# Will this change to a Trainium2 kernel pass its check?

The kernel runs 3 model parts in a row (whispe, codegen350, persimmon) on the 8 cores of one Trainium2 chip. It is written with Tile and Bass and kept as a source tree under src/, which a build step joins into one file. The check builds it, runs it in the instruction-level simulator with the race detector on, and compares the outputs with a reference. The source before the change passes.

## The change

~~~diff
--- a/src/common/arena.py
+++ b/src/common/arena.py
@@ -19,7 +19,7 @@
 B2, END_B2 = lay(
     END_A,
     ("turn_q", [128, 2, 256], BF), ("turn_1", [128, 2, 256], F32), ("turn_2", [128, 2, 256], F32), ("turn_v", [128, 256], BF),
-    ("h3", [128, 16, 256], BF), ("relu3", [128, 4, 256], F32), ("bd3", [1, 2048], BF), ("land3", [128, 4, 8, 128], BF),
+    ("h3", [128, 16, 256], BF), ("relu3", [128, 4, 256], F32), ("bd3", [1, 2048], BF),
 )
 C, END_C = lay(
     END_B,
@@ -37,7 +37,7 @@
     ("vecq", [128, 256], BF), ("spread", [128, 128], BF), ("tableq", [128, 4, 256], BF),
     ("cos", [128, 512], BF), ("sin", [128, 512], BF), ("rcos", [128, 4, 16], BF), ("rsin", [128, 4, 16], BF),
     ("stat1", [128, 6, 2, 6], F32), ("mv1", [128, 6, 2], F32), ("rstd1", [128, 6], F32),
-    ("qn", [128, 768], BF), ("kn", [128, 768], BF), ("qa", [65, 2, 768], BF), ("ka", [65, 2, 768], BF), ("v", [128, 6, 128], BF),
+    ("qn", [128, 768], BF), ("kn", [128, 768], BF), ("qa", [128, 2, 768], BF), ("ka", [128, 2, 768], BF), ("v", [128, 6, 128], BF),
     ("mcol", [128, 2, 4], BF), ("pT", [128, 4, 2, 256], BF), ("lnsum", [128, 256], F32), ("rsum", [128, 256], F32),
     ("mixT", [128, 5, 256], BF), ("mixg", [128, 3, 8, 32], BF), ("xq", [128, 3, 256], BF), ("z", [128, 3, 256], F32),
     ("stat", [128, 6, 6], F32), ("mv", [128, 6, 2], F32), ("var", [128, 6], F32), ("rstd", [128, 6], F32),
--- a/src/common/consts.py
+++ b/src/common/consts.py
@@ -1,4 +1,4 @@
-from src.common.kit import ALU, AX, BF, row, rows_of
+from src.common.kit import ALU, AX, BF, F32, row, rows_of
 def units(K):
     nc, m = K.nc, K.mem
     nc.gpsimd.memset(m.ident[:], 1.0)
@@ -20,6 +20,8 @@
     pairs, unit = (t[:].rearrange("k (i e) -> k i e", e=2) for t in (m.swap, m.ident))
     nc.vector.tensor_scalar(out=pairs[:, :, 0], in0=unit[:, :, 1], scalar1=-1.0, scalar2=None, op0=ALU.mult)
     nc.vector.tensor_copy(out=pairs[:, :, 1], in_=unit[:, :, 0])
+    for t, eng in ((m.ka, nc.gpsimd), (m.qa, nc.vector)):
+        eng.memset(t[64:128].rearrange("p h t -> p (h t)").bitcast(F32), 0.0)
     nc.gpsimd.memset(m.ka[64:65, :, :], 1.0)
     for a in range(4):
         rows = rows_of(a)
--- a/src/common/sems.py
+++ b/src/common/sems.py
@@ -11,7 +11,7 @@
     rq sw t2 r1 rr vt vtt ve
     gn gna re sq
     f3 y3
-    sent sent_p0 sent_p1 got0 got1 fin
+    sent sent_p0 sent_p1 got0 got1 got2 last fin
 """.split()
 REMOTE = """
     hello
--- a/src/main.py
+++ b/src/main.py
@@ -19,5 +19,7 @@
         K = Kit(tc, ins, outs, Arena(nc, stack), Sems(tc))
         K.y0 = nc.dram_tensor("y0_rows", [768, 1024], BF, addr_space="Shared")
         K.y1 = nc.dram_tensor("y1_rows", [512, 1024], BF, addr_space="Shared")
+        K.y2 = nc.dram_tensor("y2_rows", [256, 1536], BF, addr_space="Shared")
+        K.y2b = nc.dram_tensor("y2_last", [256, 512], BF, addr_space="Shared")
         layers(K)
 
--- a/src/persimmon/ffn.py
+++ b/src/persimmon/ffn.py
@@ -26,13 +26,17 @@
         K.dve.wait_ge(S.dn, 20)
     split = r.rearrange("q (s T p) -> q s T p", T=2, s=8)
     K.dve.tensor_tensor(out=halves_first(hid(K)[:, m, :]), in0=split, in1=split, op=ALU.mult).then_inc(S.sq, 1)
+def down_first(K, n, T):
+    if (n, T) == (0, 0):
+        K.pe.wait_ge(K.sem.sq, 8)
+        for k in range(8):
+            K.pe.wait_ge(*landed(K, load(f"wd{k}")))
+    ffn.down(K, BLOCK, n, T, terms(K)[:4], stop=False)
+def terms(K):
+    return [(hid(K)[:, k, :], K.mem.wd3[:, k, :]) for k in range(8)]
 def down(K, n, T):
     S, mem = K.sem, K.mem
-    if (n, T) == (0, 0):
-        K.pe.wait_ge(S.sq, 8)
-        for k in range(8):
-            K.pe.wait_ge(*landed(K, load(f"wd{k}")))
-    ffn.down(K, BLOCK, n, T, [(hid(K)[:, k, :], mem.wd3[:, k, :]) for k in range(8)])
+    ffn.down(K, BLOCK, n, T, terms(K)[4:], start=False)
     part = mem.part[:].rearrange("p T a c -> p T (a c)")
     sent = [(S.sent_p0, 96), (S.sent_p1, 64)] if n == 0 else []
     cols = slice(512 * n, 512 * n + 512)
--- a/src/persimmon/loads.py
+++ b/src/persimmon/loads.py
@@ -1,14 +1,12 @@
-from src.common.exchange import HERE
 from src.common.kit import row
 def loads(K):
     S, m, w = K.sem, K.mem, lambda n: K.ins["persimmon_" + n]
     wu = w("w_up").rearrange("(f j p u) n -> p (f j) u n", f=2, j=4, u=2)
     wd = w("w_down").rearrange("(k p) n -> p k n", p=128)
     up = m.wu3[:].rearrange("p (g u) n -> p g u n", u=2)
-    out = {0: (S.r_h[1], HERE), 3: (S.r_h[2], HERE), 6: (S.r_p[0][1], HERE)}
     return [
-        *[(up[:, g], wu[:, g], *([(S.r_h[0], HERE)] if g == 6 else [])) for g in range(8)],
-        *[(m.wd3[:, k], wd[:, k], (S.q, 9) if k < 6 else (S.zp, 3), *([out[k]] if k in out else [])) for k in range(8)],
+        *[(up[:, g], wu[:, g]) for g in range(8)],
+        *[(m.wd3[:, k], wd[:, k], (S.q, 9) if k < 6 else (S.zp, 3)) for k in range(8)],
         (m.bd3[:], row(w("b_down")), (S.up, 12)),
     ]
 
--- a/src/persimmon/out.py
+++ b/src/persimmon/out.py
@@ -1,7 +1,7 @@
-from src.common.exchange import HERE, gather
+from src.common.exchange import HERE, place_rows
 from src.common.kit import quarter, rows_of
 from src.common.stream import landed
-from src.persimmon.config import load
+from src.persimmon.config import PIECES, load
 from src.persimmon.ffn import landing
 from src.persimmon.norm import ROWS
 def add(K, n):
@@ -26,9 +26,6 @@
     K.act.copy(out=m.y3[:, n, :], in_=out).then_inc(S.y3, 1)
 def send(K, n):
     K.pool.wait_ge(K.sem.y3, n + 1)
-    gather(K, K.mem.land3[:, n], K.mem.y3[:, n, :], K.sem.r_z[n])
-def store(K, n):
-    rows = K.outs[2].rearrange("(r t) (n j c) -> n j t r c", r=8, n=4, j=4)
-    for j in range(4):
-        K.sp.dma_start(out=rows[n, j], in_=K.mem.land3[rows_of(j), n])
+    dst = K.y2b[:, :] if n == PIECES - 1 else K.y2[:, 512 * n : 512 * n + 512]
+    place_rows(K, dst, K.mem.y3[:, n, :], K.sem.r_z[n])
 
--- a/src/schedule.py
+++ b/src/schedule.py
@@ -6,7 +6,7 @@
 from src.codegen350 import qkv as qkv2
 from src.codegen350 import tables
 from src.common import attention, consts, exchange, quadnorm, stream, vectors
-from src.common.exchange import HERE, SENT, SHARED
+from src.common.exchange import SENT, SHARED
 from src.persimmon import config as third
 from src.persimmon import ffn as ffn3
 from src.persimmon import loads as loads3
@@ -55,6 +55,8 @@
     K.pe.wait_ge(K.sem.hevv, 4)
     for T in range(2):
         attention.score_half(K, A, 0, 0, T)
+        K.pe.wait_ge(K.sem.tq4, 2)
+        consts.warm(K, 24, 6)
     vectors.later_vectors(K)
     attention.maxima_row(K, A, 0, 0)
     tables.turn(K)
@@ -81,12 +83,12 @@
                 quadnorm.turn(K, 0, 0)
             if b and k == 4:
                 oproj.project(K, b - 1)
+        if b < 2:
+            attention.maxima_row(K, A, b + 1, b + 1)
         attention.values(K, A, b, b, 5)
         if b == 0:
             exchange.wait_hello(K)
         oproj.deal_mix(K, b)
-        if b < 2:
-            attention.maxima_row(K, A, b + 1, b + 1)
     quadnorm.combine(K, 1)
 def whispe_ffn(K):
     oproj.finish(K, 1)
@@ -188,10 +190,11 @@
             out2.send(K, 0)
     for n in range(4):
         for T in range(2):
+            ffn3.down_first(K, n, T)
+            if n and T:
+                out3.add(K, n - 1)
+                out3.send(K, n - 1)
             ffn3.down(K, n, T)
-        if n:
-            out3.add(K, n - 1)
-            out3.send(K, n - 1)
     out3.add(K, 3)
     out3.send(K, 3)
 def finish(K):
@@ -202,19 +205,22 @@
     K.pool.wait_ge(S.sent, 23 * SENT)
     K.pool.wait_ge(S.sent_p0, 6 * SENT)
     K.pool.wait_ge(S.sent_p1, 4 * SENT)
-    for n in range(4):
-        K.act.wait_ge(S.r_z[n], HERE)
+    for n in range(3):
+        K.dve.wait_ge(S.r_z[n], SHARED)
+    K.dve.nop().then_inc(S.got2, 1)
+    K.act.wait_ge(S.r_z[3], SHARED)
+    K.act.nop().then_inc(S.last, 1)
     K.pool.nop().then_inc(S.fin, 1)
     K.act.nop().then_inc(S.fin, 1)
 def weights(K):
     stream.stream(K, 0, loads1.first_loads(K))
     stream.stream(K, first.load("wo0"), loads1.loads(K))
     stream.stream(K, second.load("wq"), loads2.loads(K), depth=4)
-    stream.stream(K, third.load("wu0"), loads3.loads(K), depth=2)
+    stream.stream(K, third.load("wu0"), loads3.loads(K), depth=4)
 def layers(K):
     S, m = K.sem, K.mem
     prelude(K)
-    done = {(S.got0, 1): [K.y0[:, :]], (S.got1, 1): [K.y1[:, :]], (S.fin, 2): [*(t[:] for t in m.placed), m.psum[:]]}
+    done = {(S.got0, 1): [K.y0[:, :]], (S.got1, 1): [K.y1[:, :]], (S.got2, 1): [K.y2[:, :]], (S.last, 1): [K.y2b[:, :]], (S.fin, 2): [*(t[:] for t in m.placed), m.psum[:]]}
     with K.tc.tile_critical(name="layers", done=done):
         weights(K)
         whispe_heads(K)
@@ -225,6 +231,6 @@
         finish(K)
     K.sp.dma_start(out=K.outs[0][:, :], in_=K.y0[:, :])
     K.sp.dma_start(out=K.outs[1][:, :], in_=K.y1[:, :])
-    for n in range(4):
-        out3.store(K, n)
+    K.sp.dma_start(out=K.outs[2][:, 0:1536], in_=K.y2[:, :])
+    K.sp.dma_start(out=K.outs[2][:, 1536:2048], in_=K.y2b[:, :])
 
~~~

## Review

The change touches the arena, constants, semaphores, weight loads, output sends and the schedule. What order do the instructions take in src/schedule.py before the change, from the prelude on?

~~~text
$ cat -n src/schedule.py | sed -n '20,99p'
20	def prelude(K):
21	    consts.vectors(K)
22	    consts.units(K)
23	    consts.masks(K)
24	    consts.first_columns(K)
25	def whispe_heads(K):
26	    A = first.HEADS
27	    K.act.preload_act_table_set("natural_log_exp_and_others")
28	    consts.warm(K, 44, 6)
29	    stats(K, 0)
30	    for i in (0, 1):
31	        norm_in.normalize(K, i)
32	        norm_in.turn(K, i)
33	    consts.warm(K, 12, 6)
34	    stats(K, 1)
35	    norm_in.gain(K, 0)
36	    for i in (2, 3):
37	        norm_in.normalize(K, i)
38	        norm_in.turn(K, i)
39	    stats(K, 2)
40	    qkv.project(K, 0)
41	    norm_in.gain(K, 1)
42	    keep(K, 0)
43	    for i in (4, 5):
44	        norm_in.normalize(K, i)
45	        norm_in.turn(K, i)
46	    qkv.project(K, 1)
47	    norm_in.gain(K, 2)
48	    keep(K, 1)
49	    qkv.project(K, 2)
50	    keep(K, 2)
51	    exchange.hello(K)
52	    tables.widen(K)
53	    vectors.quad_tables(K)
54	    K.pe.wait_ge(K.sem.hev, 20)
55	    K.pe.wait_ge(K.sem.hevv, 4)
56	    for T in range(2):
57	        attention.score_half(K, A, 0, 0, T)
58	    vectors.later_vectors(K)
59	    attention.maxima_row(K, A, 0, 0)
60	    tables.turn(K)
61	    K.pe.wait_ge(K.sem.aug, 12)
62	def stats(K, b):
63	    for i in (2 * b, 2 * b + 1):
64	        norm_in.stats(K, i)
65	def keep(K, b):
66	    for x in range(3):
67	        qkv.keep(K, b, x)
68	def whispe_rounds(K):
69	    A = first.HEADS
70	    for b in range(3):
71	        for k in range(6):
72	            attention.piece(K, A, b, b, k)
73	            if k:
74	                attention.values(K, A, b, b, k - 1)
75	            if b < 2 and k in (1, 3):
76	                attention.score_half(K, A, b + 1, b + 1, k // 2)
77	            if b == 2 and k == 0:
78	                quadnorm.combine(K, 0)
79	                oproj.finish(K, 0)
80	            if b == 2 and k == 3:
81	                quadnorm.turn(K, 0, 0)
82	            if b and k == 4:
83	                oproj.project(K, b - 1)
84	        attention.values(K, A, b, b, 5)
85	        if b == 0:
86	            exchange.wait_hello(K)
87	        oproj.deal_mix(K, b)
88	        if b < 2:
89	            attention.maxima_row(K, A, b + 1, b + 1)
90	    quadnorm.combine(K, 1)
91	def whispe_ffn(K):
92	    oproj.finish(K, 1)
93	    quadnorm.turn(K, 1, 1)
94	    for m in range(4):
95	        ffn1.up(K, 0, m)
96	    oproj.project(K, 2)
97	    ffn1.down_first(K, 0)
98	    quadnorm.combine(K, 2)
99	    oproj.finish(K, 2)
~~~

Lines 54 to 61 of src/schedule.py show the score halves before vectors.later_vectors, tables.turn and a wait on aug. The change adds a wait on tq4 at 2 inside that loop. In which function of src/common/vectors.py do the tq4 increments lie, and is it called before or after the new wait at lines 53 to 58 of the schedule?

~~~text
$ cat -n src/common/vectors.py | sed -n '1,19p'
1	from src.common.kit import BF, rows_of
2	def quad_tables(K):
3	    S, m = K.sem, K.mem
4	    K.pe.wait_ge(S.qe, 9)
5	    for a in range(4):
6	        K.pe.matmul(m.bank(4 + a)[:, 0:256], lhsT=m.spread[rows_of(a)][0:4], rhs=m.vecq[rows_of(a)][0:4], start=True, stop=True).then_inc(S.tp4, 1)
7	    for a in (0, 2):
8	        K.act.wait_ge(S.tp4, a + 2)
9	        K.act.copy(out=m.tableq[:, a : a + 2, :], in_=m.bank(4 + a, 2).rearrange("p (a c) -> p a c", a=2)[:, :, 0:256]).then_inc(S.tq4, 1)
10	def later_vectors(K):
11	    S, m = K.sem, K.mem
12	    out = m.bank(7).bitcast(BF)
13	    K.pe.wait_ge(S.tq4, 2)
14	    for v in range(4):
15	        part = m.vecb[:, v:256:2] if v < 2 else m.vecb[:, 128 * (v - 2) : 128 * (v - 1)]
16	        ins = K.pe.transpose(out[:, 32 * v : 32 * v + 24], part, m.ident[0:24, 0:24])
17	    ins.then_inc(S.col, 1)
18	    K.dve.wait_ge(S.col, 1)
19	    K.dve.tensor_copy(out=m.colb[:], in_=out[:, 0:128].rearrange("p (v r) -> p v r", v=4)[:, :, 0:24]).then_inc(S.colv, 1)
~~~

Lines 7 to 9 show both tq4 increments in quad_tables, called at line 53 of the schedule ahead of the new wait at 2. Which bank does consts.warm write, and what do its arguments mean?

~~~text
$ cat -n src/common/consts.py | sed -n '1,58p'
1	from src.common.kit import ALU, AX, BF, row, rows_of
2	def units(K):
3	    nc, m = K.nc, K.mem
4	    nc.gpsimd.memset(m.ident[:], 1.0)
5	    nc.gpsimd.affine_select(out=m.ident[:], in_=m.ident[:], pattern=[[-1, 128]], compare_op=ALU.is_equal, fill=0.0, base=0, channel_multiplier=1)
6	    nc.vector.memset(m.ones[:], 1.0)
7	    nc.vector.memset(m.half[:], -0.5)
8	    nc.vector.memset(m.sel[:], 0.0)
9	    nc.vector.tensor_reduce(out=m.s16[:], in_=m.ident[:].rearrange("k (r p) -> k p r", r=8), axis=AX.X, op=ALU.add)
10	    for T in range(2):
11	        nc.vector.tensor_copy(out=m.sel[:, T, 16 * T : 16 * T + 16], in_=m.s16[:])
12	    nc.vector.tensor_reduce(out=m.s32[:], in_=m.ident[:].rearrange("k (j t) -> k t j", j=4), axis=AX.X, op=ALU.add)
13	    for j in range(4):
14	        nc.vector.tensor_scalar(out=m.quad[:, j, :], in0=m.s32[:], scalar1=0.25, scalar2=None, op0=ALU.mult)
15	def masks(K):
16	    nc, m = K.nc, K.mem
17	    for mask, sign in ((m.mask_qk, 1), (m.mask_kq, -1)):
18	        nc.gpsimd.memset(mask[:], 0.0)
19	        nc.gpsimd.affine_select(out=mask[:], in_=mask[:], pattern=[[-sign, 128]], compare_op=ALU.is_ge, fill=-1e30, base=0, channel_multiplier=sign)
20	    pairs, unit = (t[:].rearrange("k (i e) -> k i e", e=2) for t in (m.swap, m.ident))
21	    nc.vector.tensor_scalar(out=pairs[:, :, 0], in0=unit[:, :, 1], scalar1=-1.0, scalar2=None, op0=ALU.mult)
22	    nc.vector.tensor_copy(out=pairs[:, :, 1], in_=unit[:, :, 0])
23	    nc.gpsimd.memset(m.ka[64:65, :, :], 1.0)
24	    for a in range(4):
25	        rows = rows_of(a)
26	        unit = m.ident[rows, 32 * a : 32 * a + 4][0:4].unsqueeze(2).broadcast_to([4, 4, 32])
27	        nc.gpsimd.tensor_copy(out=m.spread[rows][0:4].rearrange("p (j t) -> p j t", j=4), in_=unit)
28	def vectors(K):
29	    nc, m, ins = K.nc, K.mem, K.ins
30	    w = lambda n: ins["whispe_" + n]
31	    load = lambda dst, src: nc.scalar.dma_start(out=dst, in_=src)
32	    for at, n in ((0, "g_a"), (4, "b_a")):
33	        load(m.veca[at : at + 4, :], w(n).rearrange("(j c) -> j c", j=4))
34	    load(m.veca[8:9, 0:128], row(w("b_q")))
35	    load(m.veca[8:9, 128:256], row(w("b_k")))
36	    load(m.bv1[:], row(w("b_v")))
37	    for a, n in enumerate(("whispe_g_m", "whispe_b_m", "codegen350_g_a", "codegen350_b_a")):
38	        load(m.vecq[rows_of(a)][0:4], ins[n].rearrange("(j c) -> j c", j=4))
39	    at = 0
40	    for n in ("whispe_b_up", "codegen350_b_up", "persimmon_b_up", "persimmon_g_m", "persimmon_b_m"):
41	        src = ins[n].rearrange("(r c) -> r c", c=256)
42	        load(m.vecb[at : at + src.shape[0]], src)
43	        at += src.shape[0]
44	    for t, n in ((m.rcos, "cos"), (m.rsin, "sin")):
45	        load(t[:], ins["codegen350_" + n].rearrange("(i p) f -> p i f", p=128))
46	    load(m.bo1[:], row(w("b_o")))
47	    load(m.bd1[:], row(w("b_down")))
48	    load(m.bd2[:], row(ins["codegen350_b_down"]))
49	def first_columns(K):
50	    nc, m = K.nc, K.mem
51	    out = K.mem.bank(7).bitcast(BF)
52	    for v in range(4):
53	        part = m.veca[:, v:256:2] if v < 2 else m.veca[:, 128 * (v - 2) : 128 * (v - 1)]
54	        nc.tensor.transpose(out[:, 32 * v : 32 * v + 9], part, m.ident[0:9, 0:9])
55	    nc.vector.tensor_copy(out=m.cola[:], in_=out[:, 0:128].rearrange("p (v r) -> p v r", v=4)[:, :, 0:9])
56	def warm(K, n, bank):
57	    for _ in range(n):
58	        K.pe.matmul(K.mem.bank(bank)[:, 0:128], lhsT=K.mem.ident[:], rhs=K.mem.ident[:], start=True, stop=True)
~~~

Consts line 58 makes warm write the first 128 columns of the named bank. Where does src/common/arena.py place ka, qa, land3 and every neighbour?

~~~text
$ cat -n src/common/arena.py | sed -n '1,64p'
1	from math import prod
2	from concourse import mybir
3	from src.common.kit import BF, F32
4	BASE, TOP = 16512, 229344
5	def lay(at, *rows):
6	    plan = {}
7	    for name, shape, dtype in rows:
8	        plan[name] = (shape, dtype, at)
9	        at += (prod(shape[1:]) * (4 if dtype == F32 else 2) + 31) // 32 * 32
10	    return plan, at
11	A, END_A = lay(
12	    BASE,
13	    ("x", [128, 6, 1024], BF), ("h1", [128, 8, 768], BF),
14	    ("wq1", [128, 8, 128], BF), ("wk1", [128, 8, 128], BF), ("wv1", [128, 8, 128], BF),
15	    ("bv1", [1, 128], BF), ("bo1", [1, 1024], BF),
16	)
17	A3, END_A3 = lay(BASE, ("wd3", [128, 8, 2048], BF))
18	B, END_B = lay(END_A, ("wo1", [128, 8, 1024], BF), ("wu1", [128, 8, 512], BF), ("wd1", [128, 4, 1024], BF))
19	B2, END_B2 = lay(
20	    END_A,
21	    ("turn_q", [128, 2, 256], BF), ("turn_1", [128, 2, 256], F32), ("turn_2", [128, 2, 256], F32), ("turn_v", [128, 256], BF),
22	    ("h3", [128, 16, 256], BF), ("relu3", [128, 4, 256], F32), ("bd3", [1, 2048], BF), ("land3", [128, 4, 8, 128], BF),
23	)
24	C, END_C = lay(
25	    END_B,
26	    ("wq2", [128, 8, 128], BF), ("wk2", [128, 8, 128], BF), ("wv2", [128, 8, 128], BF),
27	    ("wo2", [128, 1024], BF), ("wu2", [128, 8, 512], BF), ("wd2", [128, 4, 1024], BF),
28	)
29	D, END_D = lay(END_C, ("wu3", [128, 16, 1024], BF))
30	E, END_E = lay(
31	    END_D,
32	    ("ident", [128, 128], BF), ("ones", [128, 128], BF), ("sel", [128, 2, 32], BF),
33	    ("quad", [128, 4, 32], F32), ("mask_qk", [128, 128], BF), ("mask_kq", [128, 128], BF),
34	    ("swap", [128, 128], BF), ("s16", [128, 16], F32), ("s32", [128, 32], F32), ("half", [128, 1], F32),
35	    ("veca", [9, 256], BF), ("vecb", [24, 256], BF), ("cola", [128, 4, 9], F32), ("colb", [128, 4, 24], F32),
36	    ("bd1", [1, 1024], BF), ("bd2", [1, 1024], BF),
37	    ("vecq", [128, 256], BF), ("spread", [128, 128], BF), ("tableq", [128, 4, 256], BF),
38	    ("cos", [128, 512], BF), ("sin", [128, 512], BF), ("rcos", [128, 4, 16], BF), ("rsin", [128, 4, 16], BF),
39	    ("stat1", [128, 6, 2, 6], F32), ("mv1", [128, 6, 2], F32), ("rstd1", [128, 6], F32),
40	    ("qn", [128, 768], BF), ("kn", [128, 768], BF), ("qa", [65, 2, 768], BF), ("ka", [65, 2, 768], BF), ("v", [128, 6, 128], BF),
41	    ("mcol", [128, 2, 4], BF), ("pT", [128, 4, 2, 256], BF), ("lnsum", [128, 256], F32), ("rsum", [128, 256], F32),
42	    ("mixT", [128, 5, 256], BF), ("mixg", [128, 3, 8, 32], BF), ("xq", [128, 3, 256], BF), ("z", [128, 3, 256], F32),
43	    ("stat", [128, 6, 6], F32), ("mv", [128, 6, 2], F32), ("var", [128, 6], F32), ("rstd", [128, 6], F32),
44	    ("cent", [128, 2, 256], F32), ("hq", [128, 2, 256], BF), ("hT", [128, 6, 256], BF),
45	    ("every", [128, 3, 8, 256], BF), ("hid", [128, 2, 4, 256], BF), ("part", [128, 2, 2, 1024], BF), ("pe", [128, 3, 2, 1024], BF),
46	    ("y", [128, 5, 256], BF), ("y3", [128, 4, 128], BF),
47	)
48	E0, _ = lay(E["pe"][2], ("wide", [128, 2, 4, 128], BF))
49	PRELUDE = ("s16", "s32", "veca")
50	assert A3["wd3"][2] + 6 * 4096 <= A["wq1"][2]
51	assert END_A3 <= END_A and END_B2 <= END_B and END_E <= TOP, (END_A3 - END_A, END_B2 - END_B, END_E - TOP)
52	class Arena:
53	    def __init__(self, nc, stack):
54	        stack.enter_context(nc.sbuf_tensor("arena", [128, TOP - BASE], mybir.dt.uint8))
55	        self.psum = stack.enter_context(nc.psum_tensor("banks", [128, 8 * 512], F32))
56	        self.placed = []
57	        for plan in (A, A3, B, B2, C, D, E, E0):
58	            for name, (shape, dtype, at) in plan.items():
59	                t = nc.alloc_sbuf_tensor_at(name, shape, dtype, offset=at)
60	                setattr(self, name, t)
61	                if name not in PRELUDE:
62	                    self.placed.append(t)
63	    def bank(self, i, n=1):
64	        return self.psum[:, 512 * i : 512 * (i + n)]
~~~

Consts line 58 makes warm write 128 columns of bank 6, and its ordering is still open. What do gather and place_rows in src/common/exchange.py send, and which semaphore counts do HERE, SENT and SHARED name?

~~~text
$ cat -n src/common/exchange.py | sed -n '1,16p'
1	from src.common.kit import CORES
2	HERE, SHARED, SENT = 16, 32, 16
3	def hello(K):
4	    K.pool.remote_sem_update_broadcast(K.sem.hello, K.sem.sent, bir_kernel_barrier=CORES)
5	def wait_hello(K):
6	    K.pool.wait_ge(K.sem.hello, HERE)
7	def _send(K, dst, src, arrival, sent, **pattern):
8	    K.pool.remote_dma_broadcast_einops(dst, src, remote_sem=arrival, local_sem=sent, **pattern)
9	def gather(K, dst, src, arrival):
10	    _send(K, dst, src, arrival, K.sem.sent, repeat="R p f -> S p R f")
11	def deal_tokens(K, dst, src, arrival):
12	    _send(K, dst, src, arrival, K.sem.sent, rearrange="R p (S t) -> S p R t", sizes={"S": 8})
13	def deal_rows(K, dst, src, arrival, sent):
14	    _send(K, dst, src, arrival, sent, rearrange="R (S p) T f -> S (R p) T f")
15	def place_rows(K, dst, src, arrival):
16	    _send(K, dst, src, arrival, K.sem.sent, repeat="R (j t) c -> S (R t) (j c)", sizes={"j": 4})
~~~

Arena lines 9 and 40 show qa and ka without packing by partition, and lines 12 to 17 wd3 over x and h1; exchange line 2 gives HERE 16, SHARED 32 and SENT 16, and line 16 shows place_rows. How does src/common/stream.py use depth and the gate entries removed from the loads?

~~~text
$ cat -n src/common/stream.py | sed -n '1,17p'
1	from src.common.sems import RING
2	def stream(K, first, loads, depth=RING):
3	    ring = K.sem.ring
4	    for k, (dst, src, *gates) in enumerate(loads, first):
5	        for gate in gates:
6	            K.sp.wait_ge(*gate)
7	        if k >= RING:
8	            K.sp.wait_ge(ring[k % RING], 16 * (k // RING))
9	        if k >= depth and depth < RING:
10	            K.sp.wait_ge(ring[(k - depth) % RING], 16 * ((k - depth) // RING + 1))
11	        K.sp.dma_start(out=dst, in_=src).then_inc(ring[k % RING], 16)
12	def landed(K, k):
13	    return K.sem.ring[k % RING], 16 * (k // RING + 1)
14	def by_chunk(ap):
15	    return ap.rearrange("(j p u) n -> p j u n", j=4, u=2)
16	def chunked(t):
17	    return t.rearrange("p (j u) n -> p j u n", u=2)
~~~

Stream lines 5 to 11 show gates and depth as waits on SP ahead of each load. How does src/common/ffn.py handle start, stop, banks and waits in down?

~~~text
$ cat -n src/common/ffn.py | sed -n '1,41p'
1	from src.common.exchange import deal_rows
2	from src.common.kit import ACT, halves_first
3	def slot_of(K, t):
4	    return K.mem.bank(t % 4 // 2)[:, 256 * (t % 2) : 256 * (t % 2) + 256]
5	def up(K, i, m, weight, chunks, rhs):
6	    S, t = K.sem, 4 * i + m
7	    if t >= 4 and t % 2 == 0:
8	        K.pe.wait_ge(S.ge, t - 2)
9	    for c in range(chunks):
10	        ins = K.pe.matmul(slot_of(K, t), lhsT=weight[:, c, 128 * m : 128 * m + 128], rhs=rhs(c), start=c == 0, stop=c == chunks - 1)
11	    ins.then_inc(S.up, 1)
12	def gelu(K, i, m, bias, hid):
13	    S, t = K.sem, 4 * i + m
14	    K.act.wait_ge(S.up, t + 2 - t % 2)
15	    if i >= 2 and m == 0:
16	        K.act.wait_ge(S.dn, 4 * (i - 1))
17	    K.act.activation(out=halves_first(hid), in_=slot_of(K, t), func=ACT.Gelu_apprx_tanh, bias=bias).then_inc(S.ge, 1)
18	def down(K, i, n, T, terms, start=True, stop=True):
19	    S, d = K.sem, 4 * i + 2 * n + T
20	    e = d // 2
21	    if e >= 2 and start:
22	        K.pe.wait_ge((S.ea, S.ev)[T], e - 1)
23	    for k, (l, r) in enumerate(terms):
24	        ins = K.pe.matmul(
25	            K.mem.bank(2 + d % 4), lhsT=l[:, 128 * T : 128 * T + 128], rhs=r[:, 512 * n : 512 * n + 512],
26	            start=start and k == 0, stop=stop and k == len(terms) - 1,
27	        )
28	    if stop:
29	        ins.then_inc(S.dn, 1)
30	def keep(K, i, n, T, dst, sent=()):
31	    S, d = K.sem, 4 * i + 2 * n + T
32	    eng = (K.act, K.dve)[T]
33	    for gate in sent:
34	        eng.wait_ge(*gate)
35	    eng.wait_ge(S.dn, d + 1)
36	    (K.act.copy if T == 0 else K.dve.tensor_copy)(out=dst, in_=K.mem.bank(2 + d % 4)).then_inc((S.ea, S.ev)[T], 1)
37	def deal(K, i, n, dst, src, arrival, sent):
38	    S, e = K.sem, 2 * i + n
39	    K.pool.wait_ge(S.ea, e + 1)
40	    K.pool.wait_ge(S.ev, e + 1)
41	    deal_rows(K, dst, src, arrival, sent)
~~~

The ffn lines 18 to 29 show that start alone waits on ea or ev and stop alone increments dn, in banks 2 to 5. The old src/schedule.py order has both halves of down n before add n-1. What does src/persimmon/ffn.py do after its matmuls in down, and which banks and counts does it use?

~~~text
$ cat -n src/persimmon/ffn.py | sed -n '1,45p'
1	from src.common import ffn
2	from src.common.exchange import deal_rows
3	from src.common.kit import ACT, ALU, halves_first
4	from src.common.stream import landed
5	from src.persimmon.config import BLOCK, CHUNKS, load
6	from src.persimmon.norm import wait_chunk
7	def hid(K):
8	    return K.mem.hid[:].rearrange("p b m t -> p (b m) t")
9	def up(K, m):
10	    def rhs(c):
11	        if m == 0:
12	            if c % 2 == 0:
13	                K.pe.wait_ge(*landed(K, load(f"wu{c // 2}")))
14	            wait_chunk(K, c)
15	        return K.mem.h3[:, c, :]
16	    ffn.up(K, BLOCK, m, K.mem.wu3, CHUNKS, rhs)
17	def relu(K, m):
18	    S, mem, t = K.sem, K.mem, 4 * BLOCK + m
19	    K.act.wait_ge(S.up, t + 2 - t % 2)
20	    if m >= 4:
21	        K.act.wait_ge(S.sq, m - 3)
22	    r = mem.relu3[:, m % 4, :]
23	    K.act.activation(out=r, in_=ffn.slot_of(K, t), func=ACT.Relu, bias=mem.colb[:, 2 + m % 2, 4 + m // 2 : 5 + m // 2]).then_inc(S.ge, 1)
24	    K.dve.wait_ge(S.ge, t + 1)
25	    if m == 0:
26	        K.dve.wait_ge(S.dn, 20)
27	    split = r.rearrange("q (s T p) -> q s T p", T=2, s=8)
28	    K.dve.tensor_tensor(out=halves_first(hid(K)[:, m, :]), in0=split, in1=split, op=ALU.mult).then_inc(S.sq, 1)
29	def down(K, n, T):
30	    S, mem = K.sem, K.mem
31	    if (n, T) == (0, 0):
32	        K.pe.wait_ge(S.sq, 8)
33	        for k in range(8):
34	            K.pe.wait_ge(*landed(K, load(f"wd{k}")))
35	    ffn.down(K, BLOCK, n, T, [(hid(K)[:, k, :], mem.wd3[:, k, :]) for k in range(8)])
36	    part = mem.part[:].rearrange("p T a c -> p T (a c)")
37	    sent = [(S.sent_p0, 96), (S.sent_p1, 64)] if n == 0 else []
38	    cols = slice(512 * n, 512 * n + 512)
39	    ffn.keep(K, BLOCK, n, T, part[:, T, cols], sent)
40	    if T == 1:
41	        K.pool.wait_ge(S.ea, 2 * BLOCK + n + 1)
42	        K.pool.wait_ge(S.ev, 2 * BLOCK + n + 1)
43	        deal_rows(K, landing(K, n), part[:, :, cols], S.r_l[n], S.sent)
44	def landing(K, n):
45	    return K.mem.pe[:, 1:3].rearrange("q s T c -> q (s T c)").rearrange("q (n T c) -> q n T c", n=4, T=2)[:, n]
~~~

The effect of splitting down depends on what stands between its halves. Which engines, banks and waits do add and send in src/persimmon/out.py use?

~~~text
$ cat -n src/persimmon/out.py | sed -n '1,33p'
1	from src.common.exchange import HERE, gather
2	from src.common.kit import quarter, rows_of
3	from src.common.stream import landed
4	from src.persimmon.config import load
5	from src.persimmon.ffn import landing
6	from src.persimmon.norm import ROWS
7	def add(K, n):
8	    S, m, out = K.sem, K.mem, K.mem.bank(6 + n % 2)[:, 0:128]
9	    if n == 0:
10	        K.pe.wait_ge(S.yq, 5)
11	        K.pe.wait_ge(S.hs, 6)
12	        K.pe.wait_ge(*landed(K, load("bd")))
13	    if n >= 2:
14	        K.pe.wait_ge(S.y3, n - 1)
15	    for j in range(4):
16	        K.pe.matmul(out[rows_of(j)], lhsT=m.ones[0:1, 0:32], rhs=m.bd3[0:1, 512 * n + 128 * j : 512 * n + 128 * j + 128], start=True, stop=False)
17	    for j in range(4):
18	        src = 2 * (n % 2) + j // 2
19	        K.pe.matmul(out[rows_of(j)], lhsT=m.ident[:, rows_of(src)], rhs=m.y[:, ROWS, quarter(j % 2, 128)], start=False, stop=False)
20	    K.pe.wait_ge(S.r_l[n], HERE)
21	    for T in range(2):
22	        for j in range(4):
23	            ins = K.pe.matmul(out[rows_of(j)], lhsT=m.sel[:, T, :], rhs=landing(K, n)[:, T, quarter(j, 128)], start=False, stop=T == 1)
24	    ins.then_inc(S.f3, 1)
25	    K.act.wait_ge(S.f3, n + 1)
26	    K.act.copy(out=m.y3[:, n, :], in_=out).then_inc(S.y3, 1)
27	def send(K, n):
28	    K.pool.wait_ge(K.sem.y3, n + 1)
29	    gather(K, K.mem.land3[:, n], K.mem.y3[:, n, :], K.sem.r_z[n])
30	def store(K, n):
31	    rows = K.outs[2].rearrange("(r t) (n j c) -> n j t r c", r=8, n=4, j=4)
32	    for j in range(4):
33	        K.sp.dma_start(out=rows[n, j], in_=K.mem.land3[rows_of(j), n])
~~~

Add lines 8 to 26 use banks 6 and 7. Opened hazards include x under wd3 with the gates gone, bank 6 under warm, memset lanes, and y2. What do the projections of the first layer in src/whispe/qkv.py increment, and which lanes of ka and qa does keep write?

~~~text
$ cat -n src/whispe/qkv.py | sed -n '1,40p'
1	from src.common.kit import ACT, block, heads
2	from src.common.stream import landed
3	from src.whispe.config import load
4	from src.whispe.norm_in import wait_chunk
5	def bank_qk(K, b):
6	    return K.mem.bank(4 + b % 2)
7	def bank_v(K, b):
8	    return K.mem.bank(6 + b % 2)[:, 0:256]
9	def project(K, b):
10	    S, m, o = K.sem, K.mem, bank_qk(K, b)
11	    if b == 2:
12	        K.pe.wait_ge(S.qe, 3)
13	    for x, (w, name) in enumerate(((m.wq1, "wq"), (m.wk1, "wk"))):
14	        K.pe.wait_ge(*landed(K, load(name)))
15	        for c in range(8):
16	            if x == 0:
17	                wait_chunk(K, b, c)
18	            ins = K.pe.matmul(o[:, 256 * x : 256 * x + 256], lhsT=w[:, c, :], rhs=m.h1[:, c, block(b)], start=c == 0, stop=c == 7)
19	        ins.then_inc(S.q, 1)
20	    K.pe.wait_ge(*landed(K, load("wv")))
21	    for T in range(2):
22	        out, at = bank_v(K, b)[:, 128 * T : 128 * T + 128], 256 * b + 128 * T
23	        K.pe.matmul(out, lhsT=m.ones[0:1, 0:128], rhs=m.bv1[:], start=True, stop=False)
24	        for c in range(8):
25	            ins = K.pe.matmul(out, lhsT=m.h1[:, c, at : at + 128], rhs=m.wv1[:, c, :], start=False, stop=c == 7)
26	    ins.then_inc(S.q, 1)
27	def keep(K, b, x):
28	    S, m = K.sem, K.mem
29	    K.act.wait_ge(S.q, 3 * b + max(x + 1, 2))
30	    if x == 2:
31	        K.act.copy(out=m.v[:, 2 * b : 2 * b + 2, :], in_=bank_v(K, b).rearrange("p (T c) -> p T c", T=2)).then_inc(S.qe, 1)
32	        return
33	    dst, apart = ((m.qn, m.qa), (m.kn, m.ka))[x]
34	    bias = m.cola[:, 2 + x, 8:9]
35	    K.act.activation(out=dst[:, block(b)], in_=bank_qk(K, b)[:, 256 * x : 256 * x + 256], func=ACT.Identity, bias=bias).then_inc(S.qe, 1)
36	    if b == 0:
37	        K.pool.wait_ge(S.pw1, 6)
38	    K.pool.wait_ge(S.qe, 3 * b + x + 1)
39	    for h in range(2):
40	        K.pool.tensor_copy(out=apart[0:64, h, block(b)], in_=dst[heads(h), block(b)]).then_inc(S.aug, 1)
~~~

Who reads x and writes h1 in src/whispe/norm_in.py, and does any reader come after the ninth q increment?

~~~text
$ cat -n src/whispe/norm_in.py | sed -n '1,53p'
1	from src.common.kit import ACT, ALU, BF, EPS, block
2	from src.common.stream import landed
3	from src.whispe.config import load
4	def stats(K, i):
5	    S, m = K.sem, K.mem
6	    st, mv, rstd = m.stat1[:, i], m.mv1[:, i, :], m.rstd1[:, i : i + 1]
7	    K.dve.wait_ge(*landed(K, load(f"x{i}")))
8	    for g in range(2):
9	        ins = K.dve.bn_stats(out=st[:, g, :], in_=m.x[:, i, 512 * g : 512 * g + 512])
10	    ins.then_inc(S.dv, 1)
11	    K.dve.wait_ge(S.dv, 2 * i + 1)
12	    K.dve.bn_aggr(out=mv, in_=st.rearrange("p g s -> p (g s)")).then_inc(S.dv, 1)
13	    K.dve.wait_ge(S.dv, 2 * i + 2)
14	    K.dve.tensor_scalar(out=rstd, in0=mv[:, 1:2], scalar1=EPS, scalar2=None, op0=ALU.add).then_inc(S.st, 1)
15	    K.pool.wait_ge(S.st, i + 1)
16	    K.pool.tensor_tensor(out=rstd, in0=rstd, in1=m.half[:], op=ALU.pow).then_inc(S.pw1, 1)
17	def normalize(K, i):
18	    S, m = K.sem, K.mem
19	    K.dve.wait_ge(S.pw1, i + 1)
20	    x = m.x[:, i, :]
21	    K.dve.tensor_scalar(out=x, in0=x, scalar1=m.mv1[:, i, 0:1], scalar2=m.rstd1[:, i : i + 1], op0=ALU.subtract, op1=ALU.mult).then_inc(S.nrm, 1)
22	def turned(K, b):
23	    return K.mem.bank(2 * (b % 2), 2).bitcast(BF).rearrange("p (c t) -> p c t", c=8)
24	def turn(K, i):
25	    S, m, b = K.sem, K.mem, i // 2
26	    K.pe.wait_ge(S.nrm, i + 1)
27	    if b == 2 and i % 2 == 0:
28	        K.pe.wait_ge(S.hev, 8)
29	    for c in range(8):
30	        j, u = divmod(c, 2)
31	        at = 128 * (i % 2)
32	        ins = K.pe.transpose(turned(K, b)[:, c, at : at + 128], m.x[:, i, 256 * j + u : 256 * (j + 1) : 2], m.ident[:])
33	    ins.then_inc(S.tr, 1)
34	def gain(K, b):
35	    S, m = K.sem, K.mem
36	    engines = (K.act,) if b < 2 else (K.act, K.dve)
37	    for eng in engines:
38	        eng.wait_ge(S.tr, 2 * b + 2)
39	    for c in range(8):
40	        j, u = divmod(c, 2)
41	        g, bias = m.cola[:, u, j : j + 1], m.cola[:, u, 4 + j : 5 + j]
42	        out, src = m.h1[:, c, block(b)], turned(K, b)[:, c, :]
43	        if b == 2 and c >= 4:
44	            K.dve.tensor_scalar(out=out, in0=src, scalar1=g, scalar2=bias, op0=ALU.mult, op1=ALU.add).then_inc(S.hevv, 1)
45	        else:
46	            K.act.activation(out=out, in_=src, func=ACT.Identity, scale=g, bias=bias).then_inc(S.hev, 1)
47	def wait_chunk(K, b, c):
48	    if b < 2:
49	        K.pe.wait_ge(K.sem.hev, 8 * b + c + 1)
50	    elif c >= 4:
51	        K.pe.wait_ge(K.sem.hevv, c - 3)
52	    else:
53	        K.pe.wait_ge(K.sem.hev, 16 + c + 1)
~~~

Qkv lines 13 to 26 put the ninth q increment after every h1 matmul of block 2 on the tensor engine, and arena lines 13 and 17 keep wd3 loads 0 to 5 on x and h1. Where do bo1 reads and zp increments stand in src/whispe/oproj.py, which guard loads 6 and 7 of wd3 after the gate on r_p is gone?

~~~text
$ cat -n src/whispe/oproj.py | sed -n '1,37p'
1	from src.common import quadnorm
2	from src.common.attention import mix
3	from src.common.exchange import HERE, deal_tokens
4	from src.common.kit import ALU, quarter, rows_of
5	from src.common.stream import landed
6	from src.whispe.config import HEADS, load
7	def deal_mix(K, b):
8	    S, m = K.sem, K.mem
9	    mix(K, HEADS, b, b)
10	    K.pool.wait_ge(S.mix, b + 1)
11	    deal_tokens(K, m.mixg[:, b], m.mixT[:, b, :], S.r_mix[b])
12	def project(K, b):
13	    S, m, out = K.sem, K.mem, K.mem.bank(7)[:, 0:256]
14	    if b:
15	        K.pe.wait_ge(S.hs, b)
16	    else:
17	        K.pe.wait_ge(S.colv, 2)
18	        for j in range(4):
19	            K.dve.wait_ge(*landed(K, load(f"xq{j}")))
20	    for j in range(4):
21	        K.pe.matmul(out[rows_of(j)], lhsT=m.ones[0:1, 0:32], rhs=m.bo1[0:1, quarter(j)], start=True, stop=False)
22	    K.pe.wait_ge(S.r_mix[b], HERE)
23	    for s in range(8):
24	        if b == 0 and s % 2 == 0:
25	            K.pe.wait_ge(*landed(K, load(f"wo{s // 2}")))
26	        for j in range(4):
27	            ins = K.pe.matmul(out[rows_of(j)], lhsT=m.mixg[:, b, s, :], rhs=m.wo1[:, s, quarter(j)], start=False, stop=s == 7)
28	    ins.then_inc(S.zp, 1)
29	    K.dve.wait_ge(S.zp, b + 1)
30	    K.dve.tensor_tensor(out=m.z[:, b, :], in0=out, in1=m.xq[:, b, :], op=ALU.add).then_inc(S.zc, 1)
31	    K.dve.wait_ge(S.zc, b + 1)
32	    quadnorm.read(K, b, m.z[:, b, :])
33	def finish(K, b):
34	    m = K.mem
35	    if b == 0:
36	        K.dve.wait_ge(K.sem.tq4, 2)
37	    quadnorm.finish(K, b, m.z[:, b, :], m.tableq[:, 0, :], m.tableq[:, 1, :])
~~~

Oproj lines 21 to 28 read bo1 before the third zp. The column slices of y2 stay open as an encoding matter and weigh as likely allowed. Does the changed kernel build, run without a race and match the reference?

## Verdict

1. qa and ka grow to 128 lanes; arena lines 5 to 9 size tiles by free bytes, so no offset moves. The first layer's keep copies only lanes 0 to 63 (qkv line 40).
2. warm writes bank 6. The tq4 wait at 2 follows vectors lines 7 to 9, whose copies come after keep of block 2 on the activation engine.
3. The r_h and r_p gates leave the loads. Gate q at 9 follows the last h1 matmul (qkv lines 18 to 26) and the transposes of x (norm_in line 32); zp at 3 follows the last bo1 read (oproj lines 21 to 28). Depth 4 stays below RING 8.
4. down splits: start keeps the ea or ev wait, stop keeps dn; add uses banks 6 and 7, down banks 2 to 5. send n-1 now stands before deal n; add n-1 waits for r_l n-1, sent earlier, beside its waits on yq, hs and the bd load (first add) or y3 (from the third add on), and send n-1 waits on y3.
5. y2 and y2b: got2 and last follow SHARED arrivals, one increment each; sent stays 23. Open: lines read do not show whether a column slice of y2 encodes, nor how the detector compares strided bytes. This risk weighs most, likely harmless.

Forecast: passes.

## The check

~~~text
tile_stack_whispe_codegen350_persimmon.py: 32 modules, 1234 lines
Relative error of output 0 in the simulator: 3.331e-03
Relative error of output 1 in the simulator: 4.745e-03
Relative error of output 2 in the simulator: 5.641e-03
1 passed
~~~

## What the pass rests on

The check passed with relative errors 3.331e-03, 4.745e-03 and 5.641e-03, so the kernel builds and runs without a report; that includes the column slices of y2. The new matmuls in bank 6 rest on the added tq4 wait. Does the check report the activation engine's read of bank 6 when that wait alone is gone?

The added wait on tq4 at 2 in src/schedule.py holds the warm matmuls off bank 6 until the second copy in quad_tables, on the activation engine, has read banks 6 and 7. Between quad_tables and the first of these warm calls the tensor engine then has the waits on hev and hevv and the first score half, so nothing in the lines read orders the copy before the writes. Without the wait, the race detector should name a tensor-engine write of bank 6 and the activation engine's read.

~~~diff
--- a/src/schedule.py
+++ b/src/schedule.py
@@ -55,7 +55,6 @@
     K.pe.wait_ge(K.sem.hevv, 4)
     for T in range(2):
         attention.score_half(K, A, 0, 0, T)
-        K.pe.wait_ge(K.sem.tq4, 2)
         consts.warm(K, 24, 6)
     vectors.later_vectors(K)
     attention.maxima_row(K, A, 0, 0)
~~~

Data race: the race detector should report a RaceCondition or PSUM bank conflict in bank 6 between a warm matmul of consts line 58 and the activation copy of vectors line 9.

~~~text
tile_stack_whispe_codegen350_persimmon.py: 32 modules, 1233 lines
E   concourse.bass_interp.WorkerRaceCondition: Worker process crashed during simulation: 1 (exit code 1), 2 (exit code 1), 3 (exit code 1), 4 (exit code 1), 5 (exit code 1), 6 (exit code 1), 7 (exit code 1), 8 (exit code 1)
E   Worker 1 raised bass_rust.PsumBankConflict: PSUM bank conflict (core 0): Activation READ(banks) and the earlier PE WRITE(banks) both use PSUM bank 6, partitions 0-31, and nothing orders them: the earlier instruction is PE instruction #223 and engine Activation is only synchronized with PE instructions through #218. Two engines may not access one 2048-byte PSUM bank within the same 32-partition quadrant at the same time, reads included and whether or not their bytes overlap (here partitions 0-127 on PE and 0-127 on Activation): the bank is one single-ported RAM per partition and the hardware does not arbitrate. On trn2 the NEFF runs to completion and NRT reports TRAINIUM_NC_ERROR_TYPE_PSUM_COLLISION (NRT_EXEC_COMPLETED_WITH_ERR, code 1004), a colliding read can return corrupted data and a colliding Activation or DVE write is mostly dropped; measured for every pairing of a PE write, an Activation read or write and a DVE read or write in one block, clean across quadrants and across banks. Order the two with a semaphore wait, or put them on different banks. (neuron-cc's scheduler fen
E   Prior Instruction I-762 :  PE Matmult out=[dt.float32@banks_set+3072:[[4096, 128], [1, 128]]] in=[dt.bfloat16@timed_kernel/ident_119_set:[[128, 128], [1, 128]], dt.bfloat16@timed_kernel/ident_119_set:[[128, 128], [1, 128]]] start_tensor_calc=True stop_tensor_calc=True tile_size=(128, 128) tile_position=(0, 0)  layer=timed_kernel
E   Current Instruction I-750 : ACT TensorCopy wait:S[tp4]>=4 out=[dt.bfloat16@timed_kernel/tableq_137_set+512:[[1024, 128], [1, 512]]] in=[dt.float32@banks_set+3072:[[4096, 128], [512, 2], [1, 256]]]  update:S[tq4]++1 layer=timed_kernel
E   Prior WRITE AP: PhysicalAccessPattern(ap=[[4096, 128], [1, 128]], offset=3072, dtype=dt.float32, dynamic_ap_info=None, memref='banks', memsetref='banks_set', shape_register=None, bass_ap=None)
E   Current READ AP: PhysicalAccessPattern(ap=[[4096, 128], [512, 2], [1, 256]], offset=3072, dtype=dt.float32, dynamic_ap_info=None, memref='banks', memsetref='banks_set', shape_register=None, bass_ap=None)
E   Prior Instruction Traceback:
E     File "test_sim_stack_whispe_codegen350_persimmon.py", line 1161, in test_tile_stack_whispe_codegen350_persimmon
E       _rtest()
E     File "test_sim_stack_whispe_codegen350_persimmon.py", line 867, in test_tile_stack_whispe_codegen350_persimmon
E       _ret = tile_stack_whispe_codegen350_persimmon_kernel(tc, ins, outs)
E     File "src/main.py:24, in tile_stack_whispe_codegen350_persimmon_kernel
E       schedule__layers(K)
E     File "src/schedule.py:225, in schedule__layers
E       schedule__whispe_heads(K)
E     File "src/schedule.py:58, in schedule__whispe_heads
E       common_consts__warm(K, 24, 6)
E     File "src/common/consts.py:60, in common_consts__warm
E       K.pe.matmul(K.mem.bank(bank)[:, 0:128], lhsT=K.mem.ident[:], rhs=K.mem.ident[:], start=True, stop=True)
E   Current Instruction Traceback:
E     File "test_sim_stack_whispe_codegen350_persimmon.py", line 1161, in test_tile_stack_whispe_codegen350_persimmon
E       _rtest()
E     File "test_sim_stack_whispe_codegen350_persimmon.py", line 867, in test_tile_stack_whispe_codegen350_persimmon
E       _ret = tile_stack_whispe_codegen350_persimmon_kernel(tc, ins, outs)
E     File "src/main.py:24, in tile_stack_whispe_codegen350_persimmon_kernel
E       schedule__layers(K)
E     File "src/schedule.py:225, in schedule__layers
E       schedule__whispe_heads(K)
E     File "src/schedule.py:53, in schedule__whispe_heads
E       common_vectors__quad_tables(K)
E     File "src/common/vectors.py:9, in common_vectors__quad_tables
E       K.act.copy(out=m.tableq[:, a : a + 2, :], in_=m.bank(4 + a, 2).rearrange("p (a c) -> p a c", a=2)[:, :, 0:256]).then_inc(S.tq4, 1)
E   (The other workers' errors are in this exception's `raised`, and on stderr.)
1 failed
~~~

## Why

In src/schedule.py the change puts 24 warm matmuls into PSUM bank 6 after each score half in whispe_heads, behind a tensor-engine wait on tq4 at 2. The second copy in quad_tables (src/common/vectors.py line 9), on the activation engine, reads banks 6 and 7 and makes the second tq4 increment. The changed kernel passed; with that wait alone removed, the check raised PsumBankConflict between a warm write and this copy's read of bank 6. The runs do not isolate the other edits, such as the removed load gates, the split down or the column slices of y2.

The added warm writes to bank 6 in the version that passed, and the later_vectors transposes to bank 7 in the source before, stood behind tq4 at 2; the version without that wait ahead of the warm writes failed.

Read before the verdict: src/schedule.py:20-99, src/common/vectors.py:1-19, src/common/consts.py:1-58, src/common/arena.py:1-64, src/common/exchange.py:1-16, src/common/stream.py:1-17, src/common/ffn.py:1-41, src/persimmon/ffn.py:1-45, src/persimmon/out.py:1-33, src/whispe/qkv.py:1-40, src/whispe/norm_in.py:1-53, src/whispe/oproj.py:1-37.
